# Will this change to a Trainium2 kernel pass its check?

The kernel runs 3 model parts in a row (siglip, confl, internlm) on the 8 cores of one Trainium2 chip. It is written with Tile and Bass and kept as a source tree under src/, which a build step joins into one file. The check builds it, runs it in the instruction-level simulator with the race detector on, and compares the outputs with a reference. The source before the change passes.

## The change

~~~diff
--- a/src/common/exchange.py
+++ b/src/common/exchange.py
@@ -1,6 +1,22 @@
 ARRIVE = 16
+FIRST = 4
 def gather(nc, s, out, src, sem):
     return nc.gpsimd.remote_dma_broadcast_einops(out, src, remote_sem=sem, local_sem=s.sent, repeat="R p f -> S p R f")
+def gather_half(nc, a, s, h, W):
+    lo = 0
+    for hi, sem in ((FIRST * 32, s.fst[h]), (W, s.gat[h])):
+        gather(nc, s, a[f"hall{h}"][:, :, lo:hi], a[f"hsend{h}"][:, lo:hi], sem)
+        lo = hi
+def chunks(nc, s, h, K, arrived, matmuls):
+    nc.tensor.wait_ge(s.fst[h], ARRIVE * arrived)
+    for f in matmuls:
+        for c in range(FIRST):
+            f(c, c == 0, False)
+    nc.tensor.wait_ge(s.gat[h], ARRIVE * arrived)
+    for f in matmuls:
+        for c in range(FIRST, K):
+            x = f(c, False, c == K - 1)
+        yield x
 def scatter(nc, s, out, src, sem):
     return nc.gpsimd.remote_dma_broadcast_einops(out, src, remote_sem=sem, local_sem=s.sent, rearrange="R (S i) u f -> S (R i) u f")
 def credit(nc, s, sem, *bufs):
--- a/src/common/mlp.py
+++ b/src/common/mlp.py
@@ -1,20 +1,28 @@
 from concourse import mybir
 from src.common import exchange, tokens
-from src.common.exchange import ARRIVE
 ACT = mybir.ActivationFunctionType
 def up(nc, a, s, h, n, K, w, sizes, func, bias, arrived, loaded, hooks):
     t, hall, hid = nc.tensor, a[f"hall{h}"], a[f"hid{h}"]
-    t.wait_ge(s.gat[h], ARRIVE * arrived)
-    t.wait_ge(*loaded)
-    for m, rows in enumerate(sizes):
-        ps = a.f32((n + m) % 2, 256)
+    place = lambda m: a.f32((n + m) % 2, 256)[0 : sizes[m], :]
+    def tile(m):
+        return lambda c, start, stop: t.matmul(place(m), w(c, m), tokens.half(hall, c), start=start, stop=stop)
+    def free(m):
         if n + m > 1:
             t.wait_ge(s.up_act, n + m - 1)
-        for c in range(K):
-            i = t.matmul(ps[0:rows, :], w(c, m), tokens.half(hall, c), start=c == 0, stop=c == K - 1)
+    t.wait_ge(*loaded)
+    free(0)
+    free(1)
+    both = exchange.chunks(nc, s, h, K, arrived, (tile(0), tile(1)))
+    for m, rows in enumerate(sizes):
+        if m < 2:
+            i = next(both)
+        else:
+            free(m)
+            for c in range(K):
+                i = tile(m)(c, c == 0, c == K - 1)
         i.then_inc(s.up_pe, 1)
         nc.scalar.wait_ge(s.up_pe, n + m + 1)
-        nc.scalar.activation(hid[0:rows, m, :], ps[0:rows, :], func, bias=bias(m)[0:rows, 0:1]).then_inc(s.up_act, 1)
+        nc.scalar.activation(hid[0:rows, m, :], place(m), func, bias=bias(m)[0:rows, 0:1]).then_inc(s.up_act, 1)
         hooks.get(m, lambda: None)()
 def pieces(D):
     return [(u, lo, min(512, D - lo)) for u in range(2) for lo in range(0, D, 512)]
--- a/src/common/own.py
+++ b/src/common/own.py
@@ -65,7 +65,7 @@
     nc.scalar.copy(a["xown"][:, h, 0:W], place(a, h, k, W)).then_inc(s.own_act[h], 1)
 def launch(nc, a, s, h, k, W, hold=True):
     nc.gpsimd.wait_ge(s.own_dve[h], 2 * k + 2)
-    exchange.gather(nc, s, a[f"hall{h}"][:, :, 0:W], a[f"hsend{h}"][:, 0:W], s.gat[h])
+    exchange.gather_half(nc, a, s, h, W)
     if hold:
         nc.gpsimd.wait_ge(s.gat[h], ARRIVE * (k + 1))
 
--- a/src/common/sems.py
+++ b/src/common/sems.py
@@ -6,7 +6,7 @@
 cv_act sent kt_pe kt_act il_pe il_dve il_act il_sq fold_dve il_fold
 fold_pe fold_w fold_k hand_pe y_dve""".split()
 HALVES = ["own_pe", "own_dve", "own_act"]
-REMOTE = ["gat0", "gat1", "sct00", "sct01", "sct10", "sct11", "conv", "yout0", "yout1", "yout2", "last", "free"]
+REMOTE = ["fst0", "fst1", "gat0", "gat1", "sct00", "sct01", "sct10", "sct11", "conv", "yout0", "yout1", "yout2", "last", "free"]
 class Sems:
     def __init__(self, tc):
         for n in LOCAL:
@@ -15,5 +15,5 @@
             setattr(self, n, [tc.alloc_semaphore(f"{n}{h}") for h in range(2)])
         for n in REMOTE:
             setattr(self, n, tc.alloc_semaphore(n, fresh=True))
-        self.gat, self.sct = (self.gat0, self.gat1), ((self.sct00, self.sct01), (self.sct10, self.sct11))
+        self.fst, self.gat, self.sct = (self.fst0, self.fst1), (self.gat0, self.gat1), ((self.sct00, self.sct01), (self.sct10, self.sct11))
 
--- a/src/confl/conv.py
+++ b/src/confl/conv.py
@@ -11,11 +11,11 @@
 CV = (4, 7, 0, 1)
 def glu(nc, a, s, stream, h, arrived, vec):
     t, hall, w = nc.tensor, a[f"hall{h}"], a["cw_pw1"]
-    t.wait_ge(s.gat[h], ARRIVE * arrived)
-    for i in (1, 0):
+    for i in range(2):
         t.wait_ge(*stream.at(plan.PW1U + i))
-        for c in range(K):
-            x = t.matmul(a.f32(GLU[h][i], 256), w[:, i, c, :], tokens.half(hall, c), start=c == 0, stop=c == K - 1)
+    def acc(i):
+        return lambda c, start, stop: t.matmul(a.f32(GLU[h][i], 256), w[:, i, c, :], tokens.half(hall, c), start=start, stop=stop)
+    for x in exchange.chunks(nc, s, h, K, arrived, (acc(1), acc(0))):
         x.then_inc(s.glu_pe, 1)
     nc.scalar.wait_ge(s.glu_pe, 2 * h + 1)
     nc.scalar.activation(a["sig"][:, h, :], a.f32(GLU[h][1], 256), ACT.Sigmoid, bias=vec("b_gate")).then_inc(s.glu_act, 1)
--- a/src/confl/qkv.py
+++ b/src/confl/qkv.py
@@ -1,6 +1,5 @@
 from concourse import mybir
-from src.common import tokens
-from src.common.exchange import ARRIVE
+from src.common import exchange, tokens
 from src.confl import plan
 from src.confl.config import K, SCALE
 ALU = mybir.AluOpType
@@ -10,13 +9,20 @@
 def project(nc, a, s, stream, h, arrived, copies, vec, hooks={}):
     t, v, hall, w = nc.tensor, nc.vector, a[f"hall{h}"], a["cw_qkv"]
     cols = slice(h * 256, h * 256 + 256)
-    t.wait_ge(s.gat[h], ARRIVE * arrived)
     for i in range(3):
         t.wait_ge(*stream.at(plan.WQ + i))
-        if h:
-            t.wait_ge(*((s.rot_dve, 1), (s.rot_dve, 2), (s.rot_act, 1))[i])
-        for c in range(K):
-            x = t.matmul(a.f32(ACC[i], 256), w[:, i, c, :], tokens.half(hall, c), start=c == 0, stop=c == K - 1)
+    if h:
+        t.wait_ge(s.rot_dve, 2)
+    def acc(i):
+        return lambda c, start, stop: t.matmul(a.f32(ACC[i], 256), w[:, i, c, :], tokens.half(hall, c), start=start, stop=stop)
+    both = exchange.chunks(nc, s, h, K, arrived, (acc(0), acc(1)))
+    for i in range(3):
+        if i < 2:
+            x = next(both)
+        else:
+            h and t.wait_ge(s.rot_act, 1)
+            for c in range(K):
+                x = acc(i)(c, c == 0, c == K - 1)
         x.then_inc(s.rot_pe, 1)
         hooks.get(i, lambda: None)()
         if i < 2:
--- a/src/internlm/qkv.py
+++ b/src/internlm/qkv.py
@@ -1,6 +1,5 @@
 from concourse import mybir
-from src.common import tokens
-from src.common.exchange import ARRIVE
+from src.common import exchange, tokens
 from src.internlm import plan
 from src.internlm.config import B, K
 ALU = mybir.AluOpType
@@ -22,12 +21,14 @@
     t = nc.tensor
     t.wait_ge(s.il_fold, 2)
     t.wait_ge(s.kt_act, 16)
-    t.wait_ge(s.gat[1], ARRIVE * arrived)
-    for m, (bank, lo) in enumerate(OUT):
+    def acc(m, c, start, stop):
+        bank, lo = OUT[m]
+        return t.matmul(a.bank[bank][:, lo : lo + B], a["iw_qkv"][:, c, m * B : m * B + B], tokens.tile(a["hall1"], c, 1), start=start, stop=stop)
+    next(exchange.chunks(nc, s, 1, K, arrived, (lambda *how: acc(0, *how),)))
+    for m in range(1, len(OUT)):
         for c in range(K):
-            w = a["iw_qkv"][:, c, m * B : m * B + B]
-            x = t.matmul(a.bank[bank][:, lo : lo + B], w, tokens.tile(a["hall1"], c, 1), start=c == 0, stop=c == K - 1)
-        m and x.then_inc(s.il_pe, 1)
+            x = acc(m, c, c == 0, c == K - 1)
+        x.then_inc(s.il_pe, 1)
     nc.scalar.wait_ge(s.il_pe, 4)
     nc.scalar.copy(a["vT"][:, :], a.f32(7, B)).then_inc(s.il_act, 1)
 def angles(nc, a):
--- a/src/internlm/spread.py
+++ b/src/internlm/spread.py
@@ -23,5 +23,5 @@
     v.transpose(a["hsend1"][:, 0:256].rearrange("p (c t) -> p c t", c=8), xn.rearrange("p (q c) -> p c q", c=8)).then_inc(s.il_dve, 1)
 def launch(nc, a, s):
     nc.gpsimd.wait_ge(s.il_dve, 1)
-    exchange.gather(nc, s, a["hall1"][:, :, 0:256], a["hsend1"][:, 0:256], s.gat[1])
+    exchange.gather_half(nc, a, s, 1, 256)
 
--- a/src/schedule.py
+++ b/src/schedule.py
@@ -176,7 +176,7 @@
         nc.scalar.wait_ge(s.yout2, 16 * 4)
         nc.scalar.wait_ge(s.il_dve, 10)
         nc.scalar.nop().then_inc(s.fin3, 1)
-        nc.gpsimd.wait_ge(s.sent, 16 * (1 + 24 + 12 + 16 + 4 + 1))
+        nc.gpsimd.wait_ge(s.sent, 16 * (1 + 24 + 23 + 16 + 4 + 1))
         nc.gpsimd.wait_ge(s.last, 16)
         nc.gpsimd.nop().then_inc(s.fin2, 1)
     for i in (0, 2, 1):
~~~

## Review

No result has been printed yet. The change splits each half gather into two broadcasts, the first on a new semaphore (fst0 or fst1) and the second on gat. The question here is which lines of src/ name gat, hall, hsend, gather and the sent count.

~~~text
$ grep -rnE 'gat\b|gat\[|gat0|gat1|hall|hsend|gather|s\.sent|exchange\.' src
src/prologue.py:34:    wait(s.gat[1], 1)
src/prologue.py:45:    wait(s.gat[1], 3)
src/prologue.py:48:    wait(s.gat[1], 4)
src/schedule.py:135:    nc.gpsimd.wait_ge(s.gat[1], 96)
src/schedule.py:179:        nc.gpsimd.wait_ge(s.sent, 16 * (1 + 24 + 12 + 16 + 4 + 1))
src/internlm/mix.py:32:        exchange.scatter(nc, s, flat(a["recv1"])[:, cols].unsqueeze(1), part[:, cols].unsqueeze(1), arrival(s, n)[0])
src/internlm/spread.py:23:    v.transpose(a["hsend1"][:, 0:256].rearrange("p (c t) -> p c t", c=8), xn.rearrange("p (q c) -> p c q", c=8)).then_inc(s.il_dve, 1)
src/internlm/spread.py:26:    exchange.gather(nc, s, a["hall1"][:, :, 0:256], a["hsend1"][:, 0:256], s.gat[1])
src/internlm/qkv.py:25:    t.wait_ge(s.gat[1], ARRIVE * arrived)
src/internlm/qkv.py:29:            x = t.matmul(a.bank[bank][:, lo : lo + B], w, tokens.tile(a["hall1"], c, 1), start=c == 0, stop=c == K - 1)
src/common/tokens.py:1:def half(hall, c):
src/common/tokens.py:2:    return hall[:, :, c * 32 : c * 32 + 32].rearrange("p r (u i) -> p u r i", u=2)
src/common/tokens.py:3:def tile(hall, c, u):
src/common/tokens.py:4:    return hall[:, :, c * 32 + u * 16 : c * 32 + u * 16 + 16]
src/common/outputs.py:6:        nc.gpsimd.remote_dma_broadcast_einops(out, part, remote_sem=sem, local_sem=s.sent, repeat="R u i w -> S R u i w")
src/common/outputs.py:9:    nc.gpsimd.remote_dma_broadcast_einops(every, part, remote_sem=sem, local_sem=s.sent, repeat="R q i w -> S (R i) q w")
src/common/mlp.py:6:    t, hall, hid = nc.tensor, a[f"hall{h}"], a[f"hid{h}"]
src/common/mlp.py:7:    t.wait_ge(s.gat[h], ARRIVE * arrived)
src/common/mlp.py:14:            i = t.matmul(ps[0:rows, :], w(c, m), tokens.half(hall, c), start=c == 0, stop=c == K - 1)
src/common/mlp.py:58:    exchange.scatter(nc, s, a[f"recv{h}"][:, u : u + 1, 0:D], a[f"part{h}"][:, u : u + 1, 0:D], s.sct[h][u])
src/common/plan.py:22:                *both("hsend", BF, 288), ("st", F, 128, 2, 6), ("mv", F, 128, 2, 2), ("tot", F, 128, 2, 4), ("nw", F, 128, 2, 2, 4),
src/common/plan.py:27:    yield chain(22528, 55296, *both("hall", 128, 8, 288), *both("part", 128, 2, 1152), *both("recv", 128, 2, 1152), *both("hid", 128, 5, 256))
src/common/own.py:62:    v.transpose(a[f"hsend{h}"][:, 0:W].rearrange("p (c t) -> p c t", c=K), xn.rearrange("p (q c) -> p c q", c=K)).then_inc(s.own_dve[h], 1)
src/common/own.py:68:    exchange.gather(nc, s, a[f"hall{h}"][:, :, 0:W], a[f"hsend{h}"][:, 0:W], s.gat[h])
src/common/own.py:70:        nc.gpsimd.wait_ge(s.gat[h], ARRIVE * (k + 1))
src/common/exchange.py:2:def gather(nc, s, out, src, sem):
src/common/exchange.py:3:    return nc.gpsimd.remote_dma_broadcast_einops(out, src, remote_sem=sem, local_sem=s.sent, repeat="R p f -> S p R f")
src/common/exchange.py:5:    return nc.gpsimd.remote_dma_broadcast_einops(out, src, remote_sem=sem, local_sem=s.sent, rearrange="R (S i) u f -> S (R i) u f")
src/common/exchange.py:7:    i = nc.gpsimd.remote_sem_update_broadcast(sem, s.sent, release=list(bufs))
src/common/sems.py:9:REMOTE = ["gat0", "gat1", "sct00", "sct01", "sct10", "sct11", "conv", "yout0", "yout1", "yout2", "last", "free"]
src/common/sems.py:18:        self.gat, self.sct = (self.gat0, self.gat1), ((self.sct00, self.sct01), (self.sct10, self.sct11))
src/confl/conv.py:13:    t, hall, w = nc.tensor, a[f"hall{h}"], a["cw_pw1"]
src/confl/conv.py:14:    t.wait_ge(s.gat[h], ARRIVE * arrived)
src/confl/conv.py:18:            x = t.matmul(a.f32(GLU[h][i], 256), w[:, i, c, :], tokens.half(hall, c), start=c == 0, stop=c == K - 1)
src/confl/conv.py:42:    exchange.gather(nc, s, a["cstall"][:, :, :], mv[:, :, :].rearrange("p t z -> p (t z)"), s.conv)
src/confl/qkv.py:11:    t, v, hall, w = nc.tensor, nc.vector, a[f"hall{h}"], a["cw_qkv"]
src/confl/qkv.py:13:    t.wait_ge(s.gat[h], ARRIVE * arrived)
src/confl/qkv.py:19:            x = t.matmul(a.f32(ACC[i], 256), w[:, i, c, :], tokens.half(hall, c), start=c == 0, stop=c == K - 1)
src/siglip/attn.py:15:    exchange.credit(nc, s, s.free, *(a[n][:] for n in ("recv0", "recv1", "hall0", "hall1")))
src/siglip/attn.py:17:    attention.run(nc, a, s, 0, q, k, v, mix, lambda hd: a["qkvb"][0:DH, 4 + hd : 5 + hd], DH, 0, 5, {6: half0[0:2], 7: [*half0[2:4], lambda: nc.gpsimd.wait_ge(s.free, exchange.ARRIVE), sends], 8: [*half0[4:6], sends]})
~~~

The lines show gat[1] also waited at prologue.py lines 34, 45, 48 and schedule.py line 135, and a sent total at schedule.py line 179. The question here is in which order schedule.py places launches and waits.

~~~text
$ cat -n src/schedule.py | sed -n '1,75p'
1	from concourse import mybir
2	from src import prologue
3	from src.common import outputs, own, plan, vectors
4	from src.common.arena import Arena
5	from src.common.sems import Sems
6	from src.common.stream import Stream
7	from src.common.warm import table, warm
8	from src.confl import attn, chain, conv, ff, tables
9	from src.confl import plan as cplan
10	from src.confl import qkv as cqkv
11	from src.internlm import keys, mix, scores, spread
12	from src.internlm import qkv as iqkv
13	from src.siglip import attn as sattn
14	from src.siglip import chain as schain
15	from src.siglip import ff as sff
16	from src.siglip import start
17	ACT = mybir.ActivationFunctionType
18	BF = mybir.dt.bfloat16
19	def blocks(nc, a, s, stream, vs, vc, vt, full):
20	    S, C = (lambda n: a["vecS"][:, vs.col[n] :]), (lambda n: a["vecC"][:, vc.col[n] :])
21	    C1 = lambda n: C(n)[:, 0:1]
22	    key = lambda c: keys.chunk(nc, a, s, stream, c, (4, 7))
23	    got = lambda h, k, factor, seeded=False: chain.collect(nc, a, s, h, k, factor, seeded)
24	    take = lambda h: chain.handover(nc, a, s, h, 1, 288)
25	    go = lambda h, k, n: chain.settle(nc, a, s, h, k, n)
26	    out = lambda h, k: own.launch(nc, a, s, h, k, 256)
27	    keep = lambda h, k: own.save(nc, a, s, h, k, 256)
28	    def finish():
29	        vectors.keep(nc, a.f32(7, vs.w), a["vecS"][:, 0 : vs.w], (s.vec_pe, 2), s.vec_dve)
30	        for eng in (nc.scalar, nc.vector, nc.tensor):
31	            eng.wait_ge(s.vec_dve, 1)
32	    start.run(nc, a, s, stream, S("b_q"), finish)
33	    sattn.run(nc, a, s, stream)
34	    table(nc, a, ACT.Gelu_apprx_tanh, 0)
35	    warm(nc, a, 5, 4)
36	    schain.settle(nc, a, s, 0)
37	    own.launch(nc, a, s, 0, 0, 288)
38	    prologue.columns(nc, a, s, vt, vc)
39	    schain.collect(nc, a, s, 1)
40	    warm(nc, a, 4, 4)
41	    schain.settle(nc, a, s, 1)
42	    own.launch(nc, a, s, 1, 0, 288)
43	    warm(nc, a, 7, 4)
44	    for eng in (nc.scalar, nc.vector, nc.tensor):
45	        eng.wait_ge(s.vec_dve, 3)
46	    up_bias = a["vecS"][:, vs.col["b_up"] : vs.col["b_up"] + 4], S("b_up_t")
47	    sff.up(nc, a, s, stream, 0, up_bias, {})
48	    tables.loaded(nc, s, stream)
49	    tables.expand(nc, a, s, stream, a["taps"])
50	    cqkv.clear(nc, a, s)
51	    sff.down(nc, a, s, stream, 0, {})
52	    sff.up(nc, a, s, stream, 1, up_bias, {3: lambda: take(0), 4: lambda: go(0, 1, 0)})
53	    sff.down(nc, a, s, stream, 1, {1: lambda: out(0, 1)})
54	    table(nc, a, ACT.Silu, 1)
55	    tables.turn(nc, a, s)
56	    up1 = lambda h, hooks: ff.up(nc, a, s, stream, h, "f1", 10 + 4 * h, 2, C("b_f1up"), cplan.F1UP, hooks)
57	    down1 = lambda h, hooks: ff.down(nc, a, s, stream, h, "f1", 10 + 4 * h, (24 + 4 * h, 16 + 4 * h, 8), cplan.F1DOWN, hooks)
58	    up1(0, {2: lambda: take(1), 3: lambda: go(1, 1, 0)})
59	    down1(0, {0: lambda: out(1, 1)})
60	    nc.tensor.wait_ge(s.tab_dve, 3)
61	    key(0)
62	    up1(1, {2: lambda: got(0, 2, 0.5), 3: lambda: go(0, 2, 1)})
63	    own.launch(nc, a, s, 0, 2, 256, False)
64	    down1(1, {})
65	    own.seed(nc, a, s, 1, 2, 256)
66	    nc.tensor.wait_ge(s.kt_act, 2)
67	    warm(nc, a, 5, 4)
68	    cqkv.project(nc, a, s, stream, 0, 3, (24, 8), C1, {0: lambda: got(1, 2, 0.5, True), 1: lambda: go(1, 2, 1)})
69	    out(1, 2)
70	    cqkv.rotate(nc, a, s, 0)
71	    warm(nc, a, 12, 5)
72	    cqkv.project(nc, a, s, stream, 1, 3, (24, 8), C1)
73	    table(nc, a, ACT.Exp, 2)
74	    cqkv.rotate(nc, a, s, 1)
75	    keep(1, 2)
~~~

The grep left open how the later stages order their launches against the gpsimd waits. The question here is what the second part of schedule.py places around line 135 and which launches feed the sent total at line 179.

~~~text
$ cat -n src/schedule.py | sed -n '76,155p'
76	    for h in range(2):
77	        outputs.send(nc, s, full[0], a[f"y0_{h}"][:, :], h, s.yout0)
78	    attn.run(nc, a, s, stream, 8, 4, (32, 24, 8), 3)
79	    table(nc, a, ACT.Sigmoid, 3)
80	    go(0, 3, 2)
81	    out(0, 3)
82	    key(1)
83	    keep(0, 3)
84	    got(1, 3, 1.0, True)
85	    go(1, 3, 2)
86	    out(1, 3)
87	    key(2)
88	    keep(1, 3)
89	    nc.tensor.wait_ge(s.dn_act, 27)
90	    nc.tensor.wait_ge(s.dn_dve, 13)
91	    warm(nc, a, 5, 2)
92	    conv.glu(nc, a, s, stream, 0, 4, C1)
93	    warm(nc, a, 4, 2)
94	    conv.glu(nc, a, s, stream, 1, 4, C1)
95	    table(nc, a, ACT.Silu, 4)
96	    nc.tensor.wait_ge(s.kt_act, 6)
97	    conv.taps(nc, a, s)
98	    iqkv.angles(nc, a)
99	    for c in (3, 4):
100	        keys.chunk(nc, a, s, stream, c, (2, 3))
101	    conv.norm(nc, a, s, C1)
102	    nc.tensor.wait_ge(s.kt_act, 10)
103	    for j, h in enumerate((1, 0)):
104	        conv.project(nc, a, s, stream, h, (40 + 4 * j, 27 + 2 * j, 13 + 2 * j), {})
105	        own.seed(nc, a, s, h, 4, 256)
106	    nc.tensor.wait_ge(s.cv_dve, 4)
107	    for h in (1, 0):
108	        got(h, 4, 1.0, True)
109	        go(h, 4, 3)
110	        out(h, 4)
111	        for c in (5, 6) if h else ():
112	            key(c)
113	        keep(h, 4)
114	    nc.tensor.wait_ge(s.dn_act, 31)
115	    nc.tensor.wait_ge(s.dn_dve, 17)
116	    warm(nc, a, 5, 2)
117	    up2 = lambda j, h, hooks: ff.up(nc, a, s, stream, h, "f2", 18 + 4 * j, 5, C("b_f2up"), cplan.F2UP, hooks)
118	    down2 = lambda j, h, hooks, later=None: ff.down(nc, a, s, stream, h, "f2", 18 + 4 * j, (48 + 4 * j, 31 + 4 * j, 17), cplan.F2DOWN, hooks, later)
119	    for t in range(2):
120	        iqkv.fold(nc, a, s, stream, C(f"ilm_g{t}"), t)
121	    up2(0, 1, {})
122	    down2(0, 1, {})
123	    own.seed(nc, a, s, 1, 5, 256)
124	    up2(1, 0, {3: lambda: got(1, 5, 0.5, True)})
125	    def last_norm():
126	        own.average(nc, a, s, 1, 5)
127	        chain.final(nc, a, s, 1, 5)
128	        spread.square(nc, a, s)
129	    def last_spread():
130	        spread.average(nc, a, s, 11)
131	        spread.normalize(nc, a, s)
132	    rest = []
133	    down2(1, 0, {0: last_norm, 2: last_spread}, rest)
134	    spread.launch(nc, a, s)
135	    nc.gpsimd.wait_ge(s.gat[1], 96)
136	    for send in rest:
137	        send()
138	    key(7)
139	    warm(nc, a, 16, 0)
140	def tail(nc, a, s, full):
141	    outputs.send(nc, s, full[2], a["y1_1"][:, :], 0, s.yout1)
142	    table(nc, a, ACT.Exp, 5)
143	    iqkv.project(nc, a, s, 6)
144	    iqkv.rotate(nc, a, s)
145	    scores.cached(nc, a, s, lambda: (own.seed(nc, a, s, 0, 5, 256), own.total(nc, a, s, 0, 5, 256)))
146	    scores.softmax(nc, a, s, lambda: own.update(nc, a, s, 0, 5, 256, 0.5))
147	    nc.sync.wait_ge(s.yout0, 16 * 8)
148	    nc.sync.wait_ge(s.il_pe, 8)
149	    nc.sync.nop().then_inc(s.fin, 1)
150	    nc.scalar.wait_ge(s.yout1, 16 * 4)
151	    nc.scalar.nop().then_inc(s.fin1, 1)
152	    own.average(nc, a, s, 0, 5)
153	    chain.final(nc, a, s, 0, 5)
154	    nc.gpsimd.wait_ge(s.y_dve, 4)
155	    outputs.send(nc, s, full[1], a["y1_0"][:, :], 0, s.yout2)
~~~

The lines show launches for half 0 with k 0 to 4 (lines 37, 53, 63, 81, 110), for half 1 with k 0 to 4 (lines 42, 59, 69, 86, 110), spread.launch at line 134, and line 63 with hold False. The question here is which waits guard hsend writing and launch in own.py.

~~~text
$ cat -n src/common/own.py | sed -n '1,75p'
1	from concourse import mybir
2	from src.common import exchange
3	from src.common.exchange import ARRIVE
4	from src.common.rsqrt import rsqrt
5	ALU = mybir.AluOpType
6	BANK = 5
7	BIAS = (0, 1, 4, 5, 6, 7)
8	DIRECT = ((3, 4), (2, 3, 4, 5))
9	HALVED = (2, 5)
10	def place(a, h, k, W):
11	    return a.f32(BANK + h, W) if k in DIRECT[h] else a["xown"][:, h, 0:W]
12	def ones(a, h, k):
13	    return (a["selh"], a["selgh"]) if k in DIRECT[h] and k in HALVED else (a["sel"], a["selg"])
14	def stat(a, h):
15	    return a.bank[BANK + h][:, 500:502]
16	def seed(nc, a, s, h, k, W):
17	    t, ps, direct = nc.tensor, a.f32(BANK + h, W), k in DIRECT[h]
18	    t.wait_ge(s.own_dve[h], 2 * k)
19	    t.wait_ge(s.own_act[h], sum(j < k for j in DIRECT[h]))
20	    if direct:
21	        t.matmul(ps, a["ident32"][:, :], a["xown"][:, h, 0:W], start=True, stop=False, skip_group_check=True)
22	    t.matmul(ps, ones(a, h, k)[1][:, :], a["brow"][:, BIAS[k], 0:W], start=not direct, stop=False, skip_group_check=True)
23	def total(nc, a, s, h, k, W):
24	    t, ps, recv, sel = nc.tensor, a.f32(BANK + h, W), a[f"recv{h}"], ones(a, h, k)[0]
25	    for u in range(2):
26	        t.wait_ge(s.sct[h][u], ARRIVE * (k + 1))
27	        for g in range(4):
28	            i = t.matmul(ps[32 * g : 32 * g + 32, :], sel[:, u, :], recv[:, u, g * W : g * W + W], start=False, stop=u == 1, skip_group_check=True)
29	    i.then_inc(s.own_pe[h], 1)
30	def update(nc, a, s, h, k, W, factor=1.0):
31	    v, x = nc.vector, a["xown"][:, h, 0:W]
32	    v.drain()
33	    v.wait_ge(s.own_pe[h], 2 * k + 1)
34	    if k not in DIRECT[h]:
35	        v.scalar_tensor_tensor(x, a.f32(BANK + h, W), factor, x, ALU.mult, ALU.add)
36	        v.drain()
37	    rows(nc, a, s, h, place(a, h, k, W))
38	def rows(nc, a, s, h, x):
39	    v, st, mv = nc.vector, a["st"][:, h, :], a["mv"][:, h, :]
40	    v.bn_stats(st, x)
41	    v.drain()
42	    v.bn_aggr(mv, st)
43	    v.drain()
44	    v.scalar_tensor_tensor(mv[:, 1:2], mv[:, 0:1], mv[:, 0:1], mv[:, 1:2], ALU.mult, ALU.add).then_inc(s.own_dve[h], 1)
45	def average(nc, a, s, h, k):
46	    nc.tensor.wait_ge(s.own_dve[h], 2 * k + 1)
47	    nc.tensor.matmul(stat(a, h), a["gsum"][:, :], a["mv"][:, h, :], start=True, stop=True, skip_group_check=True).then_inc(s.own_pe[h], 1)
48	def moments(nc, a, s, h, k, eps):
49	    v, ps, tot = nc.vector, stat(a, h), a["tot"][:, h, :]
50	    v.wait_ge(s.own_pe[h], 2 * k + 2)
51	    v.tensor_scalar(tot[:, 1:2], ps[:, 1:2], eps, None, ALU.add)
52	    v.drain()
53	    v.scalar_tensor_tensor(tot[:, 2:3], ps[:, 0:1], ps[:, 0:1], tot[:, 1:2], ALU.mult, ALU.subtract)
54	    return ps[:, 0:1], rsqrt(v, tot[:, 2:3], a["nw"][:, h, :, 0:1])
55	def normalize(nc, a, s, h, k, W, eps, gain, bias):
56	    v, xn, tmp, K = nc.vector, a[f"xn{h}"][:, 0:W], a[f"tmp{h}"][:, 0:W], W // 32
57	    mean, r = moments(nc, a, s, h, k, eps)
58	    v.scalar_tensor_tensor(tmp, place(a, h, k, W), mean, gain, ALU.subtract, ALU.mult)
59	    v.drain()
60	    v.scalar_tensor_tensor(xn, tmp, r, bias, ALU.mult, ALU.add)
61	    v.drain()
62	    v.transpose(a[f"hsend{h}"][:, 0:W].rearrange("p (c t) -> p c t", c=K), xn.rearrange("p (q c) -> p c q", c=K)).then_inc(s.own_dve[h], 1)
63	def save(nc, a, s, h, k, W):
64	    nc.scalar.wait_ge(s.own_dve[h], 2 * k + 2)
65	    nc.scalar.copy(a["xown"][:, h, 0:W], place(a, h, k, W)).then_inc(s.own_act[h], 1)
66	def launch(nc, a, s, h, k, W, hold=True):
67	    nc.gpsimd.wait_ge(s.own_dve[h], 2 * k + 2)
68	    exchange.gather(nc, s, a[f"hall{h}"][:, :, 0:W], a[f"hsend{h}"][:, 0:W], s.gat[h])
69	    if hold:
70	        nc.gpsimd.wait_ge(s.gat[h], ARRIVE * (k + 1))
~~~

The order of launches was shown by schedule.py, and the mlp is the largest user of the split wait. The question here is which bank, weight and activation waits the unpatched mlp.py holds in up, down and its pieces.

~~~text
$ cat -n src/common/mlp.py | sed -n '1,75p'
1	from concourse import mybir
2	from src.common import exchange, tokens
3	from src.common.exchange import ARRIVE
4	ACT = mybir.ActivationFunctionType
5	def up(nc, a, s, h, n, K, w, sizes, func, bias, arrived, loaded, hooks):
6	    t, hall, hid = nc.tensor, a[f"hall{h}"], a[f"hid{h}"]
7	    t.wait_ge(s.gat[h], ARRIVE * arrived)
8	    t.wait_ge(*loaded)
9	    for m, rows in enumerate(sizes):
10	        ps = a.f32((n + m) % 2, 256)
11	        if n + m > 1:
12	            t.wait_ge(s.up_act, n + m - 1)
13	        for c in range(K):
14	            i = t.matmul(ps[0:rows, :], w(c, m), tokens.half(hall, c), start=c == 0, stop=c == K - 1)
15	        i.then_inc(s.up_pe, 1)
16	        nc.scalar.wait_ge(s.up_pe, n + m + 1)
17	        nc.scalar.activation(hid[0:rows, m, :], ps[0:rows, :], func, bias=bias(m)[0:rows, 0:1]).then_inc(s.up_act, 1)
18	        hooks.get(m, lambda: None)()
19	def pieces(D):
20	    return [(u, lo, min(512, D - lo)) for u in range(2) for lo in range(0, D, 512)]
21	def steps(nc, a, s, h, n, D, lhs, sizes, w, ready, loaded, dve=(), later=None):
22	    t, part, count = nc.tensor, a[f"part{h}"], len(pieces(D)) // 2
23	    def copied(q):
24	        mine = sum(p in dve for p in range(q))
25	        return n[1] + q - mine, n[2] + mine
26	    def step(q, u, lo, cols):
27	        if q == 0:
28	            t.wait_ge(*loaded)
29	            t.wait_ge(s.dn_act, n[1])
30	            t.wait_ge(s.dn_dve, n[2])
31	        ps, on_dve = a.f32(2 + q % 2, cols), q in dve
32	        if q > 1:
33	            before = copied(q - 1)
34	            t.wait_ge(*((s.dn_dve, before[1]) if q - 2 in dve else (s.dn_act, before[0])))
35	        for m, rows in enumerate(sizes):
36	            if q == 0 or (u == 1 and lo == 0):
37	                t.wait_ge(*ready[m] if q == 0 else ready[-1])
38	            i = t.matmul(ps, lhs(m, u), w[0:rows, m, lo : lo + cols], start=m == 0, stop=m == len(sizes) - 1)
39	        i.then_inc(s.dn_pe, 1)
40	        eng = nc.vector if on_dve else nc.scalar
41	        eng.wait_ge(s.dn_pe, n[0] + q + 1)
42	        out = part[:, u, lo : lo + cols]
43	        (eng.tensor_copy(out, ps) if on_dve else eng.copy(out, ps)).then_inc(s.dn_dve if on_dve else s.dn_act, 1)
44	        if q % count == count - 1:
45	            send = lambda: scatter(nc, a, s, h, u, D, copied(q + 1))
46	            send() if later is None else later.append(send)
47	    return [lambda q=q, p=p: step(q, *p) for q, p in enumerate(pieces(D))]
48	def down(todo, hooks):
49	    for q, step in enumerate(todo):
50	        step()
51	        hooks.get(q, lambda: None)()
52	def flush(todo):
53	    while todo:
54	        todo.pop(0)()
55	def scatter(nc, a, s, h, u, D, copies):
56	    nc.gpsimd.wait_ge(s.dn_act, copies[0])
57	    nc.gpsimd.wait_ge(s.dn_dve, copies[1])
58	    exchange.scatter(nc, s, a[f"recv{h}"][:, u : u + 1, 0:D], a[f"part{h}"][:, u : u + 1, 0:D], s.sct[h][u])
~~~

The change accumulates two groups at once, so the bank and zero region of each address matters. The question here is which lines of src/ define f32, bank, ACC, GLU, OUT, the K values and the callers of mlp up.

~~~text
$ grep -rnE 'def f32|bank\b|ACC\b|GLU\b|OUT\b|^B, |K =|K,|mlp\.up|up_act|up_pe' src
src/internlm/mix.py:23:    for n, bank in enumerate((0, 1, 2, 3)):
src/internlm/mix.py:26:            x = t.matmul(a.f32(bank), a["mixI"][:, g * 128 : g * 128 + 128], a["iw_o"][:, g, cols], start=g == 0, stop=g == 1)
src/internlm/mix.py:30:        (eng.tensor_copy if n % 2 else eng.copy)(part[:, cols], a.f32(bank)).then_inc(sem, 1)
src/internlm/config.py:2:K = 8
src/internlm/spread.py:6:BANK = 6
src/internlm/spread.py:14:    nc.tensor.matmul(a.f32(BANK, 1), a["gsum"][:, :], a["mv"][:, 1, 0:1], start=True, stop=True).then_inc(s.il_pe, 1)
src/internlm/spread.py:18:    v.tensor_scalar(tot[:, 1:2], a.f32(BANK, 1), -1.0 / 256, -EPS, ALU.mult, ALU.add)
src/internlm/scores.py:31:    return a.bank[1][:, 256:258]
src/internlm/qkv.py:7:OUT = ((0, 0), (0, B), (1, 0), (7, 0))
src/internlm/qkv.py:26:    for m, (bank, lo) in enumerate(OUT):
src/internlm/qkv.py:29:            x = t.matmul(a.bank[bank][:, lo : lo + B], w, tokens.tile(a["hall1"], c, 1), start=c == 0, stop=c == K - 1)
src/common/warm.py:1:def warm(nc, a, n, bank):
src/common/warm.py:4:        nc.tensor.matmul(a.f32(bank), a["ident"][:, :], zeros, start=True, stop=True, skip_group_check=True)
src/common/arena.py:12:        self.bank = [nc.alloc_psum_tensor(f"bank{i}", [128, 512], F32) for i in range(BANKS)]
src/common/arena.py:21:        return [self.t[n][(slice(None),) * len(self.t[n].shape)] for n in names] + [self.bank[b][:, :] for b in banks]
src/common/arena.py:24:    def f32(self, i, n=512):
src/common/arena.py:25:        return self.bank[i][:, 0:n]
src/common/arena.py:27:        return self.bank[i][:, :].bitcast(BF16)[:, 0:n]
src/common/mlp.py:5:def up(nc, a, s, h, n, K, w, sizes, func, bias, arrived, loaded, hooks):
src/common/mlp.py:12:            t.wait_ge(s.up_act, n + m - 1)
src/common/mlp.py:15:        i.then_inc(s.up_pe, 1)
src/common/mlp.py:16:        nc.scalar.wait_ge(s.up_pe, n + m + 1)
src/common/mlp.py:17:        nc.scalar.activation(hid[0:rows, m, :], ps[0:rows, :], func, bias=bias(m)[0:rows, 0:1]).then_inc(s.up_act, 1)
src/common/own.py:6:BANK = 5
src/common/own.py:15:    return a.bank[BANK + h][:, 500:502]
src/common/own.py:56:    v, xn, tmp, K = nc.vector, a[f"xn{h}"][:, 0:W], a[f"tmp{h}"][:, 0:W], W // 32
src/common/attention.py:44:    return a.bank[PV[i // 4][i % 2]][lo : lo + dh, 0:256]
src/common/sems.py:1:LOCAL = """zero up_pe up_act dn_pe dn_act dn_dve at_s at_m at_e at_r at_p at_t
src/confl/ff.py:7:    mlp.up(nc, a, s, h, n, K, lambda c, m: cols[:, c, m, :], FF, ACT.Silu, lambda m: bias[:, m : m + 1], arrived, stream.at(load), hooks)
src/confl/ff.py:10:    ready = [(s.up_act, n + m + 1) for m in range(len(FF))]
src/confl/config.py:1:D, K, W = 1024, 8, 256
src/confl/plan.py:4:(F1UP, F1DOWN, WQ, WK, WV, WO, COS, SIN, B_F1, B_O, PW1U, PW1G, PW2, B_PW2, B_F2) = range(13, 28)
src/confl/conv.py:6:from src.confl.config import D, EPS, K, TAPS
src/confl/conv.py:10:GLU = ((0, 1), (2, 3))
src/confl/conv.py:18:            x = t.matmul(a.f32(GLU[h][i], 256), w[:, i, c, :], tokens.half(hall, c), start=c == 0, stop=c == K - 1)
src/confl/conv.py:21:    nc.scalar.activation(a["sig"][:, h, :], a.f32(GLU[h][1], 256), ACT.Sigmoid, bias=vec("b_gate")).then_inc(s.glu_act, 1)
src/confl/conv.py:24:    nc.vector.scalar_tensor_tensor(a["uT"][:, 7 + 256 * h : 263 + 256 * h], a.f32(GLU[h][0], 256), vec("b_u"), a["sig"][:, h, :], ALU.add, ALU.mult).then_inc(s.glu_dve, 1)
src/confl/qkv.py:5:from src.confl.config import K, SCALE
src/confl/qkv.py:8:ACC, SWAP, VT = (0, 1, 4), (7, 2), 3
src/confl/qkv.py:19:            x = t.matmul(a.f32(ACC[i], 256), w[:, i, c, :], tokens.half(hall, c), start=c == 0, stop=c == K - 1)
(51 lines in all)
~~~

The lines showed own.launch waiting on own_dve before the gather, mlp.up waiting on up_act before the tiles with n + m > 1, and OUT, ACC and GLU placing their groups in banks. Open hazards: hall or hsend overwritten without the old wait, banks 0 and 1 reused early, weight waits moved forward, fst counts, the sent total. The question here is what the gat[1] waits of prologue.py count.

~~~text
$ cat -n src/prologue.py | sed -n '1,60p'
1	from src.common import consts, vectors
2	from src.common.exchange import ARRIVE
3	from src.confl import plan as cplan
4	from src.internlm import plan as iplan
5	from src.siglip import entry, qkv
6	from src.siglip import plan as splan
7	def first(nc, a, s, stream, ins, vs, vc, vt):
8	    splan.vectors(vs, ins)
9	    vectors.load(nc.scalar, vs, a["rowS"], s.vec_in)
10	    splan.load(nc, a, s, stream, ins)
11	    consts.make(nc, a, s)
12	    nc.sync.wait_ge(*stream.at(splan.WV))
13	    splan.load_rest(nc, a, s, stream, ins)
14	    pid = nc.sync.partition_id()
15	    cplan.load(nc, a, stream, ins, pid)
16	    cplan.vectors(vc, vt, ins, pid)
17	    iplan.vectors(vc, vt, ins)
18	    vectors.load(nc.sync, vt, a["rowT"], s.vec_in3)
19	    vectors.load(nc.sync, vc, a["rowC"], s.vec_in2)
20	    cplan.norms(nc, a, s, ins)
21	    nc.tensor.wait_ge(s.con_dve, 1)
22	    ps, loaded = a.f32(7, vs.w), (s.vec_in, 16 * len(vs.loads))
23	    vectors.columns(nc, a, vs, a["rowS"], ps, loaded, s.vec_pe, slice(0, 18))
24	    nc.scalar.wait_ge(s.vec_pe, 1)
25	    nc.scalar.copy(a["biasA"][:, :], ps[:, 0:9])
26	    nc.scalar.copy(a["gainA"][:, :], ps[:, 9:18]).then_inc(s.col_act, 1)
27	    qkv.clear(nc, a, s)
28	    entry.residual_load(nc, a, s, ins, nc.gpsimd.partition_id())
29	    nc.tensor.wait_ge(s.col_act, 1)
30	    vectors.columns(nc, a, vs, a["rowS"], ps, loaded, s.vec_pe, slice(18, None))
31	def later(nc, a, s, stream, ins):
32	    wait = lambda sem, n: nc.sync.wait_ge(sem, ARRIVE * n)
33	    nc.sync.wait_ge(s.vec_pe, 4)
34	    wait(s.gat[1], 1)
35	    iplan.keys(nc, a, stream, ins, range(2))
36	    wait(s.sct[0][1], 2)
37	    iplan.keys(nc, a, stream, ins, range(2, 5))
38	    wait(s.sct[1][1], 2)
39	    iplan.values(nc, a, stream, ins, 0, 2)
40	    wait(s.sct[0][1], 3)
41	    iplan.keys(nc, a, stream, ins, range(5, 7))
42	    wait(s.sct[1][1], 3)
43	    iplan.values(nc, a, stream, ins, 2, 3)
44	    iplan.keys(nc, a, stream, ins, range(7, 8))
45	    wait(s.gat[1], 3)
46	    iplan.values(nc, a, stream, ins, 4, 6)
47	    cplan.load_last(nc, a, stream, ins)
48	    wait(s.gat[1], 4)
49	    iplan.weights(nc, a, stream, ins, range(1))
50	    wait(s.conv, 1)
51	    iplan.weights(nc, a, stream, ins, range(1, 3))
52	    wait(s.sct[1][1], 5)
53	    iplan.last(nc, a, stream, ins)
54	    wait(s.sct[1][1], 6)
55	    iplan.values(nc, a, stream, ins, 3, 4)
56	    iplan.values(nc, a, stream, ins, 6, 8)
57	def columns(nc, a, s, vt, vc):
58	    for i, (vec, row, sem, out) in enumerate(((vt, "rowT", s.vec_in3, "taps"), (vc, "rowC", s.vec_in2, "vecC"))):
59	        ps = a.f32(i, vec.w)
60	        vectors.columns(nc, a, vec, a[row], ps, (sem, 16 * len(vec.loads)), s.vec_pe)
~~~

prologue.py lines 31 to 56 put waits on gat[1], sct and conv ahead of later loads of keys, values and weights on sync, so gat[1] likely serves as proof that memory is free. The question here is which loads src/confl/plan.py names, and whether WQ to WV and PW1U, PW1G have waits before their loads.

~~~text
$ cat -n src/confl/plan.py | sed -n '1,70p'
1	from concourse import bass
2	from src.common.vectors import spread
3	from src.confl.config import TAPS
4	(F1UP, F1DOWN, WQ, WK, WV, WO, COS, SIN, B_F1, B_O, PW1U, PW1G, PW2, B_PW2, B_F2) = range(13, 28)
5	F2UP, F2DOWN = 39, 40
6	ROW = {"b_f1down": (B_F1, 4), "b_o": (B_O, 5), "b_pw2": (B_PW2, 6), "b_f2down": (B_F2, 7)}
7	NORM = ("f1", "a", "c", "f2", "out")
8	def vectors(vec, row, ins, pid):
9	    g = lambda n: ins[f"confl_{n}"]
10	    for n in ("b_f1up", "b_f2up"):
11	        vec.add(n, g(n), 4)
12	    for n in ("b_q", "b_k", "b_v", "g_dw", "b_dw"):
13	        vec.add(n, g(n))
14	    for i, n in enumerate(("b_u", "b_gate")):
15	        vec.add(n, g("b_pw1")[bass.ds(pid * 128 + 1024 * i, 128)])
16	    row.add("taps", g("taps").rearrange("j c -> (j c)"), 1, TAPS)
17	def rows(w, k):
18	    return w.rearrange("(p c) n -> p c n", c=k)
19	def load(nc, a, stream, ins, pid):
20	    g = lambda n: ins[f"confl_{n}"]
21	    put = lambda i, out, in_: stream.load(nc.sync, i, out, in_)
22	    row = lambda n: put(ROW[n][0], a["brow"][:, ROW[n][1], 0:256], g(n).rearrange("(g w) -> g w", g=4))
23	    put(F1UP, a["cw_f1up"][:, :, :], rows(g("w_f1up"), 8))
24	    put(F1DOWN, a["cw_f1down"][:, :, :], rows(g("w_f1down"), 4))
25	    for i, n in enumerate("qkv"):
26	        put(WQ + i, a["cw_qkv"][:, i, :, :], rows(g(f"w_{n}"), 8))
27	    put(WO, a["cw_o"][:, :, :], rows(g("w_o"), 1))
28	    for i, n in enumerate(("cos", "sin")):
29	        put(COS + i, a["cs"][:, i, :, :], g(n).rearrange("(p t) e -> p t e", t=4))
30	    row("b_f1down")
31	    row("b_o")
32	    for i in range(2):
33	        put(PW1U + i, a["cw_pw1"][:, i, :, :], rows(g("w_pw1"), 8)[:, :, bass.ds(pid * 128 + 1024 * i, 128)])
34	    put(PW2, a["cw_pw2"][:, :, :], rows(g("w_pw2"), 1))
35	    row("b_pw2")
36	    row("b_f2down")
37	def norms(nc, a, s, ins):
38	    for i, n in enumerate(NORM):
39	        for j in range(2):
40	            out = a["normL"][:, 2 * i + j, :] if i < 4 else a["normO"][:, j, :]
41	            spread(nc.sync, out, ins["confl_" + ("g_", "b_")[j] + n], s.norm_in)
42	def load_last(nc, a, stream, ins):
43	    stream.load(nc.sync, F2UP, a["cw_f2up"][:, :, :], rows(ins["confl_w_f2up"], 8))
44	    stream.load(nc.sync, F2DOWN, a["cw_f2down"][:, :, :], rows(ins["confl_w_f2down"], 4))
~~~

src/confl/plan.py lines 25 to 34 issue WQ to WV and PW1U, PW1G on sync, and prologue.py line 15 calls it before later(), which closes the moved weight waits as a cycle. The confl projection moves two weight waits and the rot_dve 2 wait forward, drops the rot_dve 1 wait and keeps the group in bank 1 open through hook 0. The question here is which engines increment rot_dve and rot_act, and which banks the swap and transposes use, in src/confl/qkv.py.

~~~text
$ cat -n src/confl/qkv.py | sed -n '1,70p'
1	from concourse import mybir
2	from src.common import tokens
3	from src.common.exchange import ARRIVE
4	from src.confl import plan
5	from src.confl.config import K, SCALE
6	ALU = mybir.AluOpType
7	ACT = mybir.ActivationFunctionType
8	ACC, SWAP, VT = (0, 1, 4), (7, 2), 3
9	ORDER = ((0, 1), (1, 0))
10	def project(nc, a, s, stream, h, arrived, copies, vec, hooks={}):
11	    t, v, hall, w = nc.tensor, nc.vector, a[f"hall{h}"], a["cw_qkv"]
12	    cols = slice(h * 256, h * 256 + 256)
13	    t.wait_ge(s.gat[h], ARRIVE * arrived)
14	    for i in range(3):
15	        t.wait_ge(*stream.at(plan.WQ + i))
16	        if h:
17	            t.wait_ge(*((s.rot_dve, 1), (s.rot_dve, 2), (s.rot_act, 1))[i])
18	        for c in range(K):
19	            x = t.matmul(a.f32(ACC[i], 256), w[:, i, c, :], tokens.half(hall, c), start=c == 0, stop=c == K - 1)
20	        x.then_inc(s.rot_pe, 1)
21	        hooks.get(i, lambda: None)()
22	        if i < 2:
23	            v.wait_ge(s.rot_pe, 6 * h + i + 1)
24	            raw = a["qraw"] if i == 0 else a["kraw"]
25	            v.tensor_scalar(raw[:, cols], a.f32(ACC[i], 256), vec("b_k" if i else "b_q"), 1.0 if i else SCALE, ALU.add, ALU.mult).then_inc(s.rot_dve, 1)
26	        else:
27	            nc.scalar.wait_ge(s.rot_pe, 6 * h + 3)
28	            nc.scalar.activation(a["vraw"][:, h, :], a.f32(ACC[2], 256), ACT.Identity, bias=vec("b_v")).then_inc(s.rot_act, 1)
29	    t.wait_ge(s.dn_act, copies[0])
30	    t.wait_ge(s.dn_dve, copies[1])
31	    for i in ORDER[h]:
32	        t.wait_ge(s.rot_dve, 4 * h + i + 1)
33	        t.matmul(a.f32(SWAP[i], 256), a["swap"][:, :], (a["qraw"], a["kraw"])[i][:, cols], start=True, stop=True).then_inc(s.rot_pe, 1)
34	    t.wait_ge(s.rot_act, 2 * h + 1)
35	    for u in range(2):
36	        x = t.transpose(a.b16(VT, 256)[:, u * 128 : u * 128 + 128], a["vraw"][:, h, u * 128 : u * 128 + 128], a["ident"][:, :])
37	    x.then_inc(s.rot_pe, 1)
38	def clear(nc, a, s):
39	    nc.vector.wait_ge(s.at_s, 8)
40	    nc.vector.memset(a["qT"][64:128, 0, :], 0.0)
41	    nc.vector.memset(a["qT"][0:64, 1, :], 0.0)
42	def rotate(nc, a, s, h):
43	    v, cols = nc.vector, slice(h * 256, h * 256 + 256)
44	    for n, i in enumerate(ORDER[h]):
45	        raw, dst = ((a["qraw"], a["qT"]), (a["kraw"], a["kT"]))[i]
46	        t1 = a["rt"][:, i, :]
47	        v.wait_ge(s.rot_pe, 6 * h + 4 + n)
48	        v.tensor_tensor(t1, a.f32(SWAP[i], 256), a["sinT"][:, cols], ALU.mult)
49	        v.tensor_tensor(raw[:, cols], raw[:, cols], a["cosT"][:, cols], ALU.mult)
50	        v.drain()
51	        if i:
52	            v.tensor_tensor(dst[:, 0, cols], raw[:, cols], t1, ALU.add).then_inc(s.rot_dve, 1)
53	        else:
54	            v.tensor_tensor(dst[0:64, 0, cols], raw[0:64, cols], t1[0:64, :], ALU.add)
55	            v.tensor_tensor(dst[64:128, 1, cols], raw[64:128, cols], t1[64:128, :], ALU.add).then_inc(s.rot_dve, 1)
56	    nc.scalar.wait_ge(s.rot_pe, 6 * h + 6)
57	    nc.scalar.copy(a["V"][:, 2 * h : 2 * h + 2, 0:128], a.b16(VT, 256).rearrange("p (u e) -> p u e", u=2)).then_inc(s.rot_act, 1)
~~~

The file shows the h=0 ACC reads incrementing rot_dve on vector (line 25) and rot_act on scalar (line 28); for h=1 the patch waits for rot_dve 2 before the first two groups and for rot_act 1 before the third. The question here is which banks the collect hook uses while the group in bank 1 is open, in src/confl/chain.py.

~~~text
$ cat -n src/confl/chain.py | sed -n '1,45p'
1	from src.common import own
2	from src.confl.config import EPS, W
3	MOVES = ((0, 0, 256, 0, 0), (1, 0, 32, 0, 256), (1, 32, 224, 1, 0), (2, 0, 64, 1, 224), (2, 64, 192, 2, 0), (3, 0, 96, 2, 192), (3, 96, 160, 3, 0))
4	def collect(nc, a, s, h, k, factor, seeded=False):
5	    seeded or own.seed(nc, a, s, h, k, W)
6	    own.total(nc, a, s, h, k, W)
7	    own.update(nc, a, s, h, k, W, factor)
8	def handover(nc, a, s, h, k, Ws):
9	    v, t, x, y, ps = nc.vector, nc.tensor, a["xown"][:, h, :], a[f"y0_{h}"], a.f32(own.BANK + h, Ws)
10	    own.seed(nc, a, s, h, k, Ws)
11	    own.total(nc, a, s, h, k, Ws)
12	    v.drain()
13	    v.wait_ge(s.own_pe[h], 2 * k + 1)
14	    v.tensor_tensor(y[:, :], ps, x[:, 0:Ws], own.ALU.add).then_inc(s.y_dve, 1)
15	    t.wait_ge(s.y_dve, h + 1)
16	    for g, lo, n, src, first in MOVES:
17	        i = t.matmul(ps[32 * g : 32 * g + 32, lo : lo + n], a["ident"][:, 32 * src : 32 * src + 32], y[:, first : first + n], start=True, stop=True, skip_group_check=True)
18	    i.then_inc(s.hand_pe, 1)
19	    v.wait_ge(s.hand_pe, h + 1)
20	    v.tensor_copy(x[:, 0:W], ps[:, 0:W])
21	    v.drain()
22	    own.rows(nc, a, s, h, x[:, 0:W])
23	def norm(a, n):
24	    return (a["normL"][:, 2 * n, :], a["normL"][:, 2 * n + 1, :]) if n < 4 else (a["normO"][:, 0, :], a["normO"][:, 1, :])
25	def settle(nc, a, s, h, k, n):
26	    own.average(nc, a, s, h, k)
27	    own.normalize(nc, a, s, h, k, W, EPS, *norm(a, n))
28	def final(nc, a, s, h, k):
29	    v, x, tmp, (gain, bias) = nc.vector, own.place(a, h, k, W), a[f"tmp{h}"][:, 0:W], norm(a, 4)
30	    mean, r = own.moments(nc, a, s, h, k, EPS)
31	    v.scalar_tensor_tensor(tmp, x, mean, gain, own.ALU.subtract, own.ALU.mult)
32	    v.drain()
33	    v.scalar_tensor_tensor(a[f"y1_{h}"][:, :], tmp, r, bias, own.ALU.mult, own.ALU.add).then_inc(s.y_dve, 1)
~~~

The question here is how src/siglip/ff.py calls mlp.up, with which first tile number, tile sizes and loaded wait, and how hidden tiles are consumed.

~~~text
$ cat -n src/siglip/ff.py | sed -n '1,30p'
1	from concourse import mybir
2	from src.common import mlp
3	from src.siglip import plan
4	from src.siglip.config import D, FF, K
5	ACT = mybir.ActivationFunctionType
6	def up(nc, a, s, stream, h, bias, hooks):
7	    cols = a["sw_up"][:, :, 0:512].rearrange("p c (q m) -> p c m q", m=4)
8	    w = lambda c, m: cols[:, c, m, :] if m < 4 else a["sw_up"][:, c, 512:538]
9	    mlp.up(nc, a, s, h, 5 * h, K, w, FF, ACT.Gelu_apprx_tanh, lambda m: bias[0][:, m : m + 1] if m < 4 else bias[1][:, 0:1], 1, stream.at(plan.UP), hooks)
10	def down(nc, a, s, stream, h, hooks):
11	    lhs = lambda m, u: a[f"hid{h}"][0 : FF[m], m, u * 128 : u * 128 + 128]
12	    ready = [(s.up_act, 5 * h + m + 1) for m in range(5)]
13	    nc.tensor.wait_ge(*stream.at(plan.DOWN_T))
14	    mlp.down(mlp.steps(nc, a, s, h, (12 + 6 * h, 4 + 6 * h, 8), D, lhs, FF, a["sw_down"], ready, stream.at(plan.DOWN)), hooks)
~~~

The files show no hook with key 0 for mlp.up, FF as the tile list, bank 5 or 6 in the hooks, and ready waits on up_act before down. The question here is which waits order the last hsend1 write and gather in src/internlm/spread.py.

~~~text
$ cat -n src/internlm/spread.py | sed -n '1,26p'
1	from concourse import mybir
2	from src.common import exchange
3	from src.common.rsqrt import rsqrt
4	from src.internlm.config import EPS
5	ALU = mybir.AluOpType
6	BANK = 6
7	def square(nc, a, s):
8	    v, y, tmp = nc.vector, a["y1_1"][:, :], a["tmp1"][:, 0:256]
9	    v.drain()
10	    v.tensor_tensor_reduce(tmp, y, y, 1.0, 0.0, ALU.mult, ALU.add, a["mv"][:, 1, 0:1]).then_inc(s.il_sq, 1)
11	def average(nc, a, s, own_done):
12	    nc.tensor.wait_ge(s.il_sq, 1)
13	    nc.tensor.wait_ge(s.own_dve[1], own_done)
14	    nc.tensor.matmul(a.f32(BANK, 1), a["gsum"][:, :], a["mv"][:, 1, 0:1], start=True, stop=True).then_inc(s.il_pe, 1)
15	def normalize(nc, a, s):
16	    v, tot, xn = nc.vector, a["tot"][:, 1, :], a["xn1"][:, 0:256]
17	    v.wait_ge(s.il_pe, 1)
18	    v.tensor_scalar(tot[:, 1:2], a.f32(BANK, 1), -1.0 / 256, -EPS, ALU.mult, ALU.add)
19	    r = rsqrt(v, tot[:, 1:2], a["nw"][:, 1, :, 0:1])
20	    v.drain()
21	    v.tensor_scalar(xn, a["y1_1"][:, :], r, None, ALU.mult)
22	    v.drain()
23	    v.transpose(a["hsend1"][:, 0:256].rearrange("p (c t) -> p c t", c=8), xn.rearrange("p (q c) -> p c q", c=8)).then_inc(s.il_dve, 1)
24	def launch(nc, a, s):
25	    nc.gpsimd.wait_ge(s.il_dve, 1)
26	    exchange.gather(nc, s, a["hall1"][:, :, 0:256], a["hsend1"][:, 0:256], s.gat[1])
~~~

The last lines show spread.normalize behind il_pe. Still unread: the encoder for 128- and 160-column slices, and the ceiling of a semaphore value. The question here is whether the changed kernel builds, runs without a race and matches.

## Verdict

1. Each half gather becomes two broadcasts, columns 0 to 127 on fst and the rest on gat. TensorE accumulates chunks 0 to 3 of two groups (of one in internlm/qkv.py) before the gat wait.
2. hall: formerly gat guarded it. Each replaced PE site now waits fst and gat. Overwriting follows own.total's sct wait (own.py line 26), behind peers' matmuls. The gat-only waits in prologue.py and schedule.py line 135 precede loads of keys, values and weights and part-to-recv scatters, not hall reads. Closed.
3. fst counts: half 0 launches k 0 to 4, half 1 also has spread.launch; thresholds 1, 2, 3, 4, 5 and 6 match. A peer's next increment needs this core's scatter, emitted after its fst wait. Closed.
4. PSUM: pairs (0, 1), (1, 0), (3, 2) lie in separate banks; mlp.up has no hook 0, and the qkv hook uses bank 6. free(1) keeps the old up_act threshold. Closed.
5. Deadlock: WQ to PW1G load in prologue.first, before later(); rot_dve 2 comes from the h=0 projection. Closed.
6. sent: 5 + 5 + 1 half gathers doubled plus conv gives 23, matching line 179. Closed.
7. Open: slice encoding, fresh ids left and the semaphore ceiling were not read; the gather at line 42 of conv.py and repeated sends make refusal unlikely.
8. The heaviest risk, an fst arrival standing for gat, comes out harmless: likely passes.

Forecast: passes.

## The check

~~~text
tile_stack_siglip_confl_internlm.py: 41 modules, 1516 lines
Relative error of output 0 in the simulator: 3.649e-03
Relative error of output 1 in the simulator: 4.975e-03
Relative error of output 2 in the simulator: 6.490e-03
1 passed
~~~

## What the pass rests on

The changed kernel passed as forecast, with relative errors of at most 6.490e-03, though a pass does not show why. The question here is whether the race detector stub orders two remote broadcasts of one sender without a wait on the first one's semaphore.

~~~text
$ grep -rnE 'fifo|FIFO|same queue|in order|remote|queue' lib/concourse/race_detector.pyi
(library or docs, not printed)
~~~

Line 135 of race_detector.pyi mentions a ring and `proves_earlier_writes`; whether one completion proves an earlier broadcast is open.

~~~text
$ cat -n lib/concourse/race_detector.pyi | sed -n '72,150p'
(library or docs, not printed)
~~~

In exchange.chunks, chunks 0 to 3 of the groups passed to it are read before the gat wait, so that wait does not stand before these reads. The question here is whether a refill of hall without its fst wait is reported as a race.

The fst wait in exchange.chunks is what orders the TensorE reads of hall columns 0 to 127 behind the first broadcast, since the gat wait stands after the matmuls of chunks 0 to 3 of the groups passed to it. The edit keeps it for the first gather of each half and removes it for refills. hall then already holds bytes written through the same tensor, so the read check likely stays silent, and the race detector should name a remote write and a TensorE matmul read of hall0 that nothing orders, first in confl up1 of half 0.

~~~diff
--- a/src/common/exchange.py
+++ b/src/common/exchange.py
@@ -8,7 +8,8 @@
         gather(nc, s, a[f"hall{h}"][:, :, lo:hi], a[f"hsend{h}"][:, lo:hi], sem)
         lo = hi
 def chunks(nc, s, h, K, arrived, matmuls):
-    nc.tensor.wait_ge(s.fst[h], ARRIVE * arrived)
+    if arrived == 1:
+        nc.tensor.wait_ge(s.fst[h], ARRIVE * arrived)
     for f in matmuls:
         for c in range(FIRST):
             f(c, c == 0, False)
~~~

Likely a data race: the build should succeed, then the detector should raise RaceCondition between a TensorE matmul read of hall0 in mlp.up (mlp.py) and the first broadcast's remote write from exchange.gather, at the second gather of half 0.

~~~text
tile_stack_siglip_confl_internlm.py: 41 modules, 1517 lines
E   concourse.bass_interp.WorkerRaceCondition: Worker process crashed during simulation: 1 (exit code 1), 2 (exit code 1), 3 (exit code 1), 4 (exit code 1), 5 (exit code 1), 6 (exit code 1), 7 (exit code 1), 8 (exit code 1)
E   Worker 1 raised bass_rust.RaceCondition: Multi-core race on timed_kernel/hall0_129: prior op issued by core 0, current op issued by core 0 (detected on core 0)
E   READ(timed_kernel/hall0_129) without proper synchronization with prior op WRITE(timed_kernel/hall0_129) that updates fst0 to 18, but this READ only waited on fst0 >= 16.
E   Prior Instruction I-1606 :  PL RemoteDMABroadcastHostgenTriggerAnt wait:S[own_dve0]>=4 out=[dt.bfloat16@timed_kernel/hall0_129_set:[[2304, 128], [288, 8], [1, 128]]] in=[dt.bfloat16@timed_kernel/hsend0_116_set:[[288, 128], [1, 128]]] contiguous_bytes=256 remote_sem=175 remote_sem_name=fst0 local_sem_update=SyncUpdate(sync_type='semaphore', id=155, ant_name='sent', update_mode='sem-add-imm', update_value=16, update_reg=None) src_stride_d=0 src_stride_i=262144 src_stride_j=0 dst_stride_s=576 dst_stride_i=262144 dst_stride_j=0 dim_i=128 dim_j=1 dst_shared=False cce=0 cce_dtype=0 replica_group_size=8 port_peer_only=False  layer=timed_kernel
E   Current Instruction I-1668 :  PE Matmult wait:S[up_act]>=10 out=[dt.float32@bank0_set:[[512, 128], [1, 256]]] in=[dt.bfloat16@timed_kernel/hall0_129_set:[[2304, 128], [16, 2], [288, 8], [1, 16]], dt.bfloat16@timed_kernel/cw_f1up_199_set:[[4096, 128], [4, 128]]] start_tensor_calc=True stop_tensor_calc=False tile_size=(128, 128) tile_position=(0, 0)  layer=timed_kernel
E   Prior WRITE AP: PhysicalAccessPattern(ap=[[2304, 128], [1, 128]], offset=0, dtype=dt.bfloat16, dynamic_ap_info=None, memref='timed_kernel/hall0_129', memsetref='timed_kernel/hall0_129_set', shape_register=None, bass_ap=None)
E   Current READ AP: PhysicalAccessPattern(ap=[[2304, 128], [16, 2], [288, 8], [1, 16]], offset=0, dtype=dt.bfloat16, dynamic_ap_info=None, memref='timed_kernel/hall0_129', memsetref='timed_kernel/hall0_129_set', shape_register=None, bass_ap=None)
E   Shadow view of prior WRITE:416
E   Shadow view of current READ:904
E   Prior Instruction Traceback:
E     File "test_sim_stack_siglip_confl_internlm.py", line 1161, in test_tile_stack_siglip_confl_internlm
E       _rtest()
E     File "test_sim_stack_siglip_confl_internlm.py", line 867, in test_tile_stack_siglip_confl_internlm
E       _ret = tile_stack_siglip_confl_internlm_kernel(tc, ins, outs)
E     File "src/main.py:6, in tile_stack_siglip_confl_internlm_kernel
E       schedule__run(tc, ins, outs)
E     File "src/schedule.py:170, in schedule__run
E       schedule__blocks(nc, a, s, stream, vs, vc, vt, full)
E     File "src/schedule.py:53, in schedule__blocks
E       siglip_ff__down(nc, a, s, stream, 1, {1: lambda: out(0, 1)})
E     File "src/siglip/ff.py:14, in siglip_ff__down
E       common_mlp__down(common_mlp__steps(nc, a, s, h, (12 + 6 * h, 4 + 6 * h, 8), siglip_config__D, lhs, siglip_config__FF, a["sw_down"], ready, stream.at(siglip_plan__DOWN)), hooks)
E     File "src/common/mlp.py:59, in common_mlp__down
E       hooks.get(q, lambda: None)()
E     File "src/schedule.py:53, in <lambda>
E       siglip_ff__down(nc, a, s, stream, 1, {1: lambda: out(0, 1)})
E     File "src/schedule.py:26, in <lambda>
E       out = lambda h, k: common_own__launch(nc, a, s, h, k, 256)
E     File "src/common/own.py:68, in common_own__launch
E       common_exchange__gather_half(nc, a, s, h, W)
E     File "src/common/exchange.py:8, in common_exchange__gather_half
E       common_exchange__gather(nc, s, a[f"hall{h}"][:, :, lo:hi], a[f"hsend{h}"][:, lo:hi], sem)
E     File "src/common/exchange.py:4, in common_exchange__gather
E       return nc.gpsimd.remote_dma_broadcast_einops(out, src, remote_sem=sem, local_sem=s.sent, repeat="R p f -> S p R f")
E     File "concourse/bass.py", line 830, in remote_dma_broadcast_einops
E   Current Instruction Traceback:
E     File "test_sim_stack_siglip_confl_internlm.py", line 1161, in test_tile_stack_siglip_confl_internlm
E       _rtest()
E     File "test_sim_stack_siglip_confl_internlm.py", line 867, in test_tile_stack_siglip_confl_internlm
...
E     File "src/common/mlp.py:8, in <lambda>
E       return lambda c, start, stop: t.matmul(place(m), w(c, m), common_tokens__half(hall, c), start=start, stop=stop)
E   caused by RuntimeError: in instruction I-1668: OpDebugInfo(OpDebugInfoData { op_name: None, tensorizer_id: None, filename: Some("tile_stack_siglip_confl_internlm.py"), lineno: Some(725), bass_funcname: Some("common_mlp__up.<locals>.tile.<locals>.<lambda>"), kernel_name: Some("test_tile_stack_siglip_confl_internlm:timed_kernel"), 
E   (The other workers' errors are in this exception's `raised`, and on stderr.)
1 failed
~~~

## Why

In src/common/exchange.py, gather_half sends columns 0 to 127 of each hall on fst and the rest on gat. In chunks, TensorE waits on fst before the matmuls of chunks 0 to 3 and on gat before the later chunks, so each part is read behind its own broadcast's count. That version passed. With the fst wait kept only for the first gather of each half, the run raised RaceCondition: a PE matmul from mlp.py read hall0 having waited only on fst0 >= 16, while the prior broadcast write updated fst0 to 18. The runs do not isolate the gat wait, the other callers of chunks, the bank pairs, the moved weight waits or the sent total. In these runs, hall reads behind the count of the current gather passed, and a read backed only by the previous gather's count failed.

Read before the verdict: src/schedule.py:1-75, src/schedule.py:76-155, src/common/own.py:1-75, src/common/mlp.py:1-75, src/prologue.py:1-60, src/confl/plan.py:1-70, src/confl/qkv.py:1-70, src/confl/chain.py:1-45, src/siglip/ff.py:1-30, src/internlm/spread.py:1-26.
